# Will this change to a Trainium2 kernel pass its check?

The kernel runs 3 model parts in a row (pythia, phi, minicpm) on the 8 cores of one Trainium2 chip. It is written with Tile and Bass and kept as a source tree under src/, which a build step joins into one file. The check builds it, runs it in the instruction-level simulator with the race detector on, and compares the outputs with a reference. The source before the change passes.

## The change

~~~diff
--- a/src/common/exchange.py
+++ b/src/common/exchange.py
@@ -44,6 +44,11 @@
     def gather(self, flow, there, here, word, **sizes):
         self._broadcast(flow, there, here, repeat=word, sizes=sizes)
     def arrive(self, flow, *buffers):
+        if getattr(self, "diag", False):
+            for _ in range(7):
+                self.cc.wait_inc(flow.slot, 2, block_collective=True)
+            self.cc.wait_inc(flow.slot, flow.broadcast - 14, acquire=list(buffers), block_collective=True)
+            return
         self.cc.wait_inc(flow.slot, flow.broadcast, acquire=list(buffers))
     def reader(self, inst):
         return free_of(self.tc, inst, self.triggers, "the arrivals cover the data")
--- a/src/minicpm/config.py
+++ b/src/minicpm/config.py
@@ -21,7 +21,7 @@
 SCALE = 0.102062073
 Q = Chunks.every(10, KD)
 GATE_UP = Chunks(*((t, t + 3) for t in range(0, 18, 3)), (18, KD))
-GATED = 2
+GATED = 1
 DOWN = Chunks((0, 1), (1, 2), (2, 4), (4, 5))
 DOWN_EARLY = 3
 ROW_GC = 0
--- a/src/minicpm/front.py
+++ b/src/minicpm/front.py
@@ -65,6 +65,7 @@
 def send_new_latent(k):
     _to_sequences(k, k.kvrecv, k.kvsend)
 def send_queries(k):
+    k.xch.diag = True
     _to_sequences(k, k.qrecv, k.qsend)
 def second_cache(k):
     k.stream.run("minicpm_second_cache", loads.second_cache(k), row=SHORT)
--- a/src/phi/down.py
+++ b/src/phi/down.py
@@ -37,6 +37,8 @@
 def send_first(k):
     first = k.heir.x.shape[0]
     for tokens in (slice(0, first), slice(first, P)):
+        k.xch.diag = False
         scatter_partial(k, 0, tokens)
+    k.xch.diag = True
     k.xch.settle_broadcasts()
 
--- a/src/phi/out.py
+++ b/src/phi/out.py
@@ -22,6 +22,7 @@
 def sum0(k):
     pair_sum(k, k.rows_of[0].mine, k.recv[0][:], k.two[:], k.total[:, 0, :], letter="p")
 def send(k):
+    k.xch.diag = False
     scatter_partial(k, 1)
 def root0(k):
     to_root(k, 0)
~~~

## Review

The diff changes arrive in src/common/exchange.py so that, while diag is set, one wait on flow.slot becomes seven waits of 2 and a last wait of flow.broadcast minus 14. This look, from that hunk, asks how flow.broadcast is set and who increments flow.slot.

~~~text
$ cat -n src/common/exchange.py | sed -n '1,80p'
1	from contextlib import contextmanager
2	from concourse import bass
3	from src.common.base import BF16, CORES, D, ENG, GROUPS, P
4	from src.common.order import free_of
5	from src.common.routes import arms
6	class Flow:
7	    def __init__(self, slot):
8	        self.slot = slot
9	        self.broadcast = 0
10	        self.pieces = 0
11	class Exchange:
12	    def __init__(self, tc, arena):
13	        self.tc, self.nc, self.arena, self.cc, self.ranks, self.triggers = tc, tc.nc, arena, None, {}, []
14	    def open(self, shared, flows, counted=1, own_barrier=False):
15	        self.collective = self.tc.collective(
16	            replica_groups=GROUPS, shared_outs=shared, sems=flows + counted, alternate_barrier_sems=own_barrier
17	        )
18	        self.cc = self.collective.__enter__()
19	        self.slots = list(self.cc.sems)
20	        self.spare = [self.slots.pop() for _ in range(counted)]
21	        self.sent = self.spare.pop() if counted else None
22	        self.triggers, self.sources, self.told, self.counted = [], [], 0, 0
23	    def close(self):
24	        assert not self.slots, "flows of the block that nothing uses"
25	        for view in self.sources:
26	            self.arena.check_view(view)
27	        self.collective.__exit__(None, None, None)
28	    @contextmanager
29	    def block(self, shared, flows, **kind):
30	        self.open(shared, flows, **kind)
31	        yield self
32	        self.close()
33	    def flow(self):
34	        return Flow(self.slots.pop(0))
35	    def _broadcast(self, flow, there, here, **word):
36	        flow.broadcast += self.cc.remote_dma_broadcast_einops(
37	            there, here, remote_sem=flow.slot, local_sem=self.sent, **word
38	        )
39	        self.triggers.append(self.cc.last_trigger)
40	        self.sources.append(here)
41	        self.counted += 1
42	    def scatter(self, flow, there, here, word, **sizes):
43	        self._broadcast(flow, there, here, rearrange=word, sizes=sizes)
44	    def gather(self, flow, there, here, word, **sizes):
45	        self._broadcast(flow, there, here, repeat=word, sizes=sizes)
46	    def arrive(self, flow, *buffers):
47	        self.cc.wait_inc(flow.slot, flow.broadcast, acquire=list(buffers))
48	    def reader(self, inst):
49	        return free_of(self.tc, inst, self.triggers, "the arrivals cover the data")
50	    def _send(self, flow, there, here, arm, target, counted=True):
51	        self.cc.remote_dma(
52	            there, here, remote_sem=flow.slot, local_sem=self.sent if counted else None, pid=arm.chip[target].pnc,
53	            routing_id=arm.chip[target].rid, dma_engine_mask=arm.mask(arm.rank, target),
54	        )
55	    def swap(self, flow, there, here, shared):
56	        for arm in arms(self.tc, ENG.Pool):
57	            other = arm.rank ^ 1
58	            self._send(flow, there(arm.rank), here(arm.rank), arm, other)
59	            self.cc.wait_inc(flow.slot, arm.engines(other, arm.rank), acquire=[shared])
60	    def give(self, flow, there, here, gives):
61	        for arm in arms(self.tc, ENG.Pool):
62	            other = arm.rank ^ 1
63	            if gives(arm.rank):
64	                self._send(flow, there, here, arm, other, counted=False)
65	            else:
66	                self.cc.wait_inc(flow.slot, arm.engines(other, arm.rank), acquire=[there])
67	    def to_root(self, sends, arrived=(), last=False):
68	        self.sources += [here for _, pieces in sends for _, here in pieces(0)]
69	        for arm in arms(self.tc, ENG.Pool):
70	            for flow, pieces in sends if arm.rank else ():
71	                for there, here in pieces(arm.rank):
72	                    self._send(flow, there, here, arm, 0)
73	            if arm.rank == 0:
74	                for flow, buffers in arrived:
75	                    pieces = flow.pieces + sum(len(to(0)) for of, to in sends if of is flow)
76	                    self.cc.wait_inc(flow.slot, pieces * arm.arrivals(), acquire=buffers)
77	            if last:
78	                told = self.told + sum(len(to(0)) for _, to in sends)
79	                self._settle(told * arm.engines(arm.rank, 0) if arm.rank else 0)
80	        for flow, pieces in sends:
~~~

Lines 36 to 47 show flow.broadcast as a running sum of what remote_dma_broadcast_einops returns, and arrive waiting that sum with acquire. Line 37 names flow.slot as remote_sem. settle_broadcasts was not in those lines. This look, following the to_root lines on, asks what settle_broadcasts waits and whether another method waits on a flow's slot.

~~~text
$ cat -n src/common/exchange.py | sed -n '80,140p'
80	        for flow, pieces in sends:
81	            flow.pieces += len(pieces(0))
82	            self.told += len(pieces(0))
83	    def all_to_root(self, flow, pieces, masks, arrived):
84	        self.sources += [here for _, here in pieces(0)]
85	        union = 0
86	        for mask in masks:
87	            union |= mask
88	        for arm in arms(self.tc, ENG.Pool):
89	            root = arm.chip[0]
90	            transfers = [
91	                bass.RemoteDMATransfer(
92	                    dma_engine_mask=mask, srcs=[bass.Src(here)],
93	                    dsts=[bass.Dst(there, rid=root.rid, pnc=root.pnc, write_sem=flow.slot.sem)],
94	                )
95	                for mask, (there, here) in zip(masks, pieces(arm.rank))
96	            ]
97	            self.cc.remote_dma_fused(transfers, local_sem=self.sent)
98	            if arm.rank == 0:
99	                self.cc.wait_inc(flow.slot, CORES * sum(mask.bit_count() for mask in masks), acquire=[arrived])
100	            self._settle((self.told * arm.engines(arm.rank, 0) if arm.rank else 0) + union.bit_count())
101	    def settle_broadcasts(self):
102	        assert not self.told
103	        count = self.counted * self.nc.gpsimd.remote_dma_broadcast_local_sem_inc
104	        self.cc.wait_inc(self.sent, count, acquire_for_writing=self.sources)
105	        self.sent, self.sources, self.counted = self.spare.pop(), [], 0
106	    def _settle(self, told):
107	        count = self.counted * self.nc.gpsimd.remote_dma_broadcast_local_sem_inc + told
108	        self.cc.wait_inc(self.sent, count, acquire_for_writing=self.sources, block_collective=True)
109	    def rank(self, queue):
110	        if queue not in self.ranks:
111	            self.ranks[queue] = queue.partition_id()
112	        return self.ranks[queue]
113	    def store(self, queue, out, here, row=None):
114	        return queue.dma_start(out=out, in_=here, cond=self.rank(queue) == 0, max_dma_last_dim=row)
115	def all_to_all(k, there, here, word, **sizes):
116	    flow = k.xch.flow()
117	    k.xch.scatter(flow, there, here, word, **sizes)
118	    k.xch.arrive(flow, there)
119	def all_gather(k, whole, parts, word):
120	    flow = k.xch.flow()
121	    for there, here in parts:
122	        k.xch.gather(flow, there, here, word)
123	    k.xch.arrive(flow, whole)
124	def hand_on(k, flow, x, mine):
125	    k.xch.gather(flow, x.rearrange("p (r f) -> p r f", r=CORES), mine, "R p f -> S p R f")
126	    k.xch.arrive(flow, x)
127	class Rows:
128	    def __init__(self, whole):
129	        self.whole = whole
130	        self.slots = whole.rearrange("p (r f) -> p r f", r=CORES)
131	    def store(self, xch, queue, out):
132	        return xch.store(queue, out, self.whole, row=2048)
133	class GatheredRows(Rows):
134	    def __init__(self, k, tiles, n):
135	        super().__init__(k.nc.dram_tensor(f"{k.NAME}_rows{n}", [P, D], BF16)[:, :])
136	        self.tiles, self.n = tiles, n
137	    @property
138	    def mine(self):
139	        return self.tiles[self.n][:]
140	    def pieces(self, a, b):
~~~

The diff switches diag on in send_queries and send_first and off in send and send_first. This look, from the arrive method in the diff, asks which callers of arrive, Exchange, send_queries, send_first, GATED and diag the whole of src/ holds, so that the calls under diag can be listed.

~~~text
$ grep -rnE '\.arrive\(|Exchange\(|send_queries|send_first|GATED|diag\b|front\.send|out\.send|settle_broadcasts' src
src/pythia/down.py:68:        k.xch.settle_broadcasts()
src/common/partials.py:6:    k.xch.arrive(flow, recv[tokens])
src/common/layer.py:10:        self.stream, self.xch, self.hands = Stream(tc), Exchange(tc, arena), Handshake(tc)
src/common/exchange.py:101:    def settle_broadcasts(self):
src/common/exchange.py:118:    k.xch.arrive(flow, there)
src/common/exchange.py:123:    k.xch.arrive(flow, whole)
src/common/exchange.py:126:    k.xch.arrive(flow, x)
src/phi/down.py:37:def send_first(k):
src/phi/down.py:41:    k.xch.settle_broadcasts()
src/phi/layer.py:7:from src.phi.down import down_section, send_first
src/phi/layer.py:69:    send_first(k)
src/minicpm/config.py:24:GATED = 2
src/minicpm/front.py:67:def send_queries(k):
src/minicpm/front.py:86:    send_queries(k)
src/minicpm/plan.py:4:    B, BL, C, DOWN, DOWN_EARLY, FL, GATE_UP, GATED, H, HE, HL, HQ, KT_F, KV, NB, NL, Q, QW, REM, ROT, ROW, ROW_END, ST,
src/minicpm/plan.py:17:        "wg", lambda n: [P, 2, n, FL], lambda load: f"{'gate' if load < GATED else 'keys'} ffn",
src/minicpm/loads.py:4:    C, DOWN, DOWN_EARLY, FL, GATE_UP, GATED, KT_F, Q, QW, ROW_COS, ROW_GC, ROW_SIN,
src/minicpm/loads.py:32:    return gate_up(k, range(GATED))
src/minicpm/loads.py:34:    return gate_up(k, range(GATED, len(GATE_UP) - 1))
~~~

The grep lists arrive in src/common/partials.py:6 and exchange.py:118, 123 and 126, and send_queries at src/minicpm/front.py:86 and send_first at src/phi/layer.py:69. GATED sits in plan.py:17 and loads.py:32 to 34. This look, from the front.py hunk, asks what send_queries sends and what is sent before it.

~~~text
$ cat -n src/minicpm/front.py | sed -n '36,100p'
36	        out = k.whole16("w_uk", c)[0:HE, 0 : HL * P].rearrange("e (h c) -> e h c", c=P)
37	        turn(k, [(out[:, h, :], k.wuk[:, c, HE * h : HE * h + HE]) for h in range(HL)])
38	        k.copy_words("va"[c], k.wukt[:, :, c, :], out)
39	def project_queries(k, tiles):
40	    for t in tiles:
41	        n, at = Q.find(t)
42	        for h in range(HL):
43	            col, end = QW * at + HQ * h, k.wq[n].shape[1]
44	            window = k.wq[n][:, col : min(col + P, end)]
45	            out = k.whole("queries")[0 : window.shape[1], B * h : B * h + B]
46	            k.mm(out, window, k.xt[:, t, :], start=t == 0 and h == 0)
47	def queries_to_sbuf(k):
48	    heads = lambda ap: ap.rearrange("p (h b) -> p h b", b=B)
49	    q = k.whole("queries")[0:HQ, 0 : HL * B]
50	    k.mul("v", heads(k.qt[:]), heads(q), k.rat[:].unsqueeze(1).to_broadcast([HQ, HL, B]))
51	def absorb_w_uk(k):
52	    dst = k.qsend[:, 0 : HL * ROW].rearrange("b (h c) -> b h c", c=ROW)
53	    where = [(0, 0), (0, 1), (0, 2), (1, 0), (1, 1)]
54	    outs = [k.whole("absorbed", bank)[GROUPS[g], 0:C] for bank, g in where]
55	    rope = k.whole("rope")[0:B, 0 : HL * ROT].rearrange("b (h r) -> b h r", r=ROT)
56	    for h in range(HL):
57	        k.mm(outs[h], k.qt[0:HE, B * h : B * h + B], k.wukt[:, h].rearrange("e n c -> e (n c)"), start=True)
58	    for h in range(HL):
59	        k.mm(rope[:, h, :], k.qt[64:96, B * h : B * h + B], k.rope[64:96, :], start=h == 0)
60	    for h, (bank, _) in enumerate(where):
61	        k.copy("va"[bank], dst[:, h, 0:C], outs[h])
62	    k.copy("a", dst[:, :, C:ROW], rope)
63	def _to_sequences(k, there, here):
64	    all_to_all(k, there[:], here[:], "R (S i) f -> S (R i) f", i=BL)
65	def send_new_latent(k):
66	    _to_sequences(k, k.kvrecv, k.kvsend)
67	def send_queries(k):
68	    _to_sequences(k, k.qrecv, k.qsend)
69	def second_cache(k):
70	    k.stream.run("minicpm_second_cache", loads.second_cache(k), row=SHORT)
71	def ready(k):
72	    fills(k)
73	    rope_constants(k)
74	    transpose_w_uk(k)
75	    new_latent_constants(k)
76	    late_constants(k)
77	def begin(k):
78	    transpose_x(k)
79	def project(k):
80	    project_queries(k, range(KD))
81	    rms_to_columns(k)
82	    project_new_latent(k)
83	    send_new_latent(k)
84	    queries_to_sbuf(k)
85	    absorb_w_uk(k)
86	    send_queries(k)
87	def keys(k):
88	    rot_transposes(k, 0)
89	    left = rot_evacuations(k, 0, "va")
90	    k.stream.run("minicpm_main", loads.other_gates(k), left)
91	    rot_transposes(k, 1)
92	    early_latents(k, range(3))
93	    new_latent_rows(k)
~~~

In exchange.py lines 101 to 108 settle_broadcasts waits on self.sent, while arrive waits on flow.slot with no block_collective flag before the change. This look, from wait_inc and block_collective in the diff, asks where lib/concourse defines both.

~~~text
$ grep -rnE 'def wait_inc|block_collective|def remote_dma_broadcast_einops|remote_dma_broadcast_remote_sem_inc|remote_dma_broadcast_local_sem_inc' lib/concourse
(library or docs, not printed)
~~~

Lines 63 to 68 and 79 to 86 of front.py show send_queries calling _to_sequences, which scatters and then arrives on qrecv through all_to_all. The grep pointed to lib/concourse/tile.py:727 to 806 for wait_inc. This look asks how targets add up and which waits order readers.

~~~text
$ cat -n lib/concourse/tile.py | sed -n '727,806p'
(library or docs, not printed)
~~~

The same grep pointed to tile.py:607, in the text on tokens, blocking waits and slots. This look asks what the library states of the order between waits that block Pool and sends still to be issued.

~~~text
$ cat -n lib/concourse/tile.py | sed -n '590,668p'
(library or docs, not printed)
~~~

The wait_inc text in tile.py says that a wait with block_collective=True holds its collective's later sends, signals and waits, that the group deadlocks when one of the held sends is part of the awaited set or when a peer cannot send what the wait counts without first having such a send, and that the call declares what the slot will gain. The open hazards are partial waits met by any sender, held later sends and the memory behind GATED. This look, from the partial waits of 2, asks where the documents treat such counts.

~~~text
$ grep -rnE '[Ss]emaphore race|different increments|SemaphoreRace|semaphore_race|sem_race|ambiguous|racy wait|which increment|any of the increments' docs
(library or docs, not printed)
~~~

The waits of 2 in the diff can likely be met by several senders, which may matter for a semaphore race. This look asks where lib/concourse names a semaphore race or a wait that is met by increments from unordered senders.

~~~text
$ grep -rnE '[Ss]emaphore race|SemaphoreRace|semaphore_race|sem_race|racy wait|which increment|different increments|partial (count|wait)|intermediate (value|count)|race.detect' lib/concourse
(library or docs, not printed)
~~~

The docs grep returned no rule on partial waits, and the lib grep pointed to lib/concourse/race_detector.pyi:42 for the SemaphoreRace class, so the question stays open. This look, from that line, asks which conditions the stub states for a semaphore race and whether it mentions a count below the total of several senders.

~~~text
$ cat -n lib/concourse/race_detector.pyi | sed -n '1,70p'
(library or docs, not printed)
~~~

GATED in plan.py:17 selects between a gate ffn and a keys ffn place, and diag stays set after send_queries. This look asks which places, loads, readers of wg and later sends in src/minicpm the two changes touch.

~~~text
$ grep -rnE 'ffn|keys\b.*=|gates\(|all_to_all|hand_on|all_gather|scatter_partial|k\.wg\b|gate_up\(|GATE_UP\b|to_root' src/minicpm
src/minicpm/mix.py:2:from src.common.exchange import all_gather
src/minicpm/mix.py:6:from src.minicpm.ffn import clear_gate_slots, load_silu_table, residual
src/minicpm/mix.py:22:    all_gather(k, k.mrecv[:], [(k.mrecv[:], k.mixrow[0::8, :])], "R p f -> S (R p) f")
src/minicpm/mix.py:53:    all_gather(k, flat(k.x2t[:]), [(flat(k.x2t[:]), flat(k.x2s[0::2]))], "R p f -> S (R p) f")
src/minicpm/config.py:23:GATE_UP = Chunks(*((t, t + 3) for t in range(0, 18, 3)), (18, KD))
src/minicpm/layer.py:8:from src.minicpm.ffn import ffn
src/minicpm/layer.py:24:    k.stream.run("minicpm_gate", first_gates(k))
src/minicpm/layer.py:32:    STAGES |= {"att0": att0, "att1": att1, "att2": att2, "values": values, "mix": mix, "x2": await_x2, "ffn": ffn}
src/minicpm/front.py:2:from src.common.exchange import all_to_all
src/minicpm/front.py:64:    all_to_all(k, there[:], here[:], "R (S i) f -> S (R i) f", i=BL)
src/minicpm/front.py:90:    k.stream.run("minicpm_main", loads.other_gates(k), left)
src/minicpm/plan.py:4:    B, BL, C, DOWN, DOWN_EARLY, FL, GATE_UP, GATED, H, HE, HL, HQ, KT_F, KV, NB, NL, Q, QW, REM, ROT, ROW, ROW_END, ST,
src/minicpm/plan.py:16:    **GATE_UP.tiles(
src/minicpm/plan.py:17:        "wg", lambda n: [P, 2, n, FL], lambda load: f"{'gate' if load < GATED else 'keys'} ffn",
src/minicpm/plan.py:20:    **DOWN.tiles("wd", lambda n: [P, n, D], lambda load: f"{'att2' if load < DOWN_EARLY else 'values'} ffn"),
src/minicpm/plan.py:21:    **{f"wdl{n}": held([P, D // 2], "values ffn") for n in range(2)},
src/minicpm/plan.py:22:    "wdr": held([REM, D], "values ffn"),
src/minicpm/plan.py:25:    "gmt": held([P, KD], "meet ffn"),
src/minicpm/plan.py:26:    "s4": held([P, B], "ready ffn"),
src/minicpm/plan.py:38:    "inbox": held([P, D + CORES * NB], "meet ffn"),
src/minicpm/plan.py:39:    "xs": held([B, NL], "meet ffn"),
src/minicpm/plan.py:48:    "qsend": held([B, HL * ROW], "project ffn"),
src/minicpm/plan.py:49:    "kvsend": held([B, KV], "project ffn"),
src/minicpm/plan.py:77:    "mixrow": held([P, 640], "values ffn"),
src/minicpm/plan.py:79:    "part": held([P, NL], "mix ffn"),
src/minicpm/plan.py:80:    "x2s": held([B, KD, B], "mix ffn"),
src/minicpm/plan.py:81:    "h2t": held([P, KD, B], "ffn"),
src/minicpm/plan.py:82:    "sq2": held([P, KD, B], "ffn"),
src/minicpm/plan.py:83:    "sqs": held([P, B], "ffn"),
src/minicpm/plan.py:84:    "r2": held([P, 1], "ffn", F32),
src/minicpm/plan.py:85:    "gz": held([P, 224], "values ffn", F32),
src/minicpm/plan.py:86:    "hid": held([P, 224], "ffn"),
src/minicpm/plan.py:87:    "hidt": held([P, KT_F, B], "ffn"),
src/minicpm/plan.py:88:    "hidr": held([REM, B], "ffn"),
src/minicpm/plan.py:89:    "psend": held([P, CORES, NB], "ffn"),
src/minicpm/plan.py:90:    "fin": held([P, NB], "ffn"),
src/minicpm/attention.py:31:            keys = k.rott[rows, 4 * i : 4 * i + 4, :].rearrange("p n s -> p (n s)")
src/minicpm/attention.py:32:            k.mm(scores_bank(k, pair, g)[64 * s : 64 * s + 64, :], k.qr[rows, i, :], keys, start=True)
src/minicpm/ffn.py:2:from src.common.exchange import all_to_all
src/minicpm/ffn.py:6:from src.minicpm.config import B, DOWN, EPS, GATE_UP, KT_F, NB, NL, OUT_ENGINES, REM
(56 lines in all)
~~~

The stub lines 41 to 42 name SemaphoreRace but state no rule for it. The grep shows mix.py:22 and 53 gathering, and plan.py:17 with layer.py:24 and front.py:90 moving gate load 1 by one bound. This look, from SemaphoreRace, asks whether lib text rules on waits met by unordered increments.

~~~text
$ grep -rnE 'SemaphoreRace\b|(increment|sender|arrival|signal)s?\b.{0,50}(unordered|not ordered|ambiguous|any order|concurrent|make up the count)|(unordered|ambiguous|concurrent)\b.{0,50}(increment|semaphore|wait)|make up the count' lib/concourse
(library or docs, not printed)
~~~

The last result showed no lib text that states when SemaphoreRace is raised. The detector's rule, the memory behind GATED and the phi order therefore stay open. The question for the run is whether a wait of 2 on a slot with several senders is reported.

## Verdict

1. The change: under diag, arrive (exchange.py:46-47) replaces one non-executing marker for flow.broadcast by seven executing Pool waits of 2 and a last one of flow.broadcast minus 14, which alone carries acquire. 2. Data: the declared gains still sum to flow.broadcast, since wait_inc declares gains, so readers of qrecv or mrecv likely remain behind the full count. The broadcast's value was not read; a value under 14 would leave a negative wait. 3. Deadlock: all_to_all (115-118) and all_gather (119-123) issue their sends before arrive, so those waits hold no send of their own set. Other Pool work behind them was not read and is open. 4. GATED: plan.py:17 ties gate load 1 to the keys place, and loads.py:32-34 split the loads at the same bound; layer.py:24 and front.py:90 run them. The placed bytes were not read, so this is open but likely consistent. 5. Phi: diag is off around the scatters and on after send_first; which later arrivals it touches was not read. 6. Heaviest risk: front.py:67-68 and, with diag left on, mix.py:22 and 53 send to flow.slot from several cores (remote_sem, line 37). The old total needs every increment. A wait of 2 can be met by whichever sender lands first, and nothing read orders the senders. The detector has a SemaphoreRace class; its rule was not found, so it is weighed as likely firing.

Forecast: semaphore race.

## The check

~~~text
tile_stack_pythia_phi_minicpm_b.py: 48 modules, 2695 lines
E   concourse.bass_interp.WorkerRaceCondition: Worker process crashed during simulation: 1 (exit code 1), 5 (exit code 1), 7 (exit code 1), 8 (exit code 1)
E   Worker 1 raised bass_rust.SemaphoreRace: Pool (I-8002) waits for semaphore $124 collective_7_88 >= 82, which can be met by core 1 (I-7997) (incremented it to 82) and also by core 0 (I-7997) (incremented it to 88): on hardware the wait may pass after either.
E   (The other workers' errors are in this exception's `raised`, and on stderr.)
1 failed
~~~

## Finding the cause

The run answered that a wait of the collective at 82 can be met by core 1 (82) or core 0 (88), a SemaphoreRace. This look, from that message, asks what check.log adds on the instructions I-8002 and I-7997 and on source lines under src/.

~~~text
$ grep -rnE 'I-8002|I-7997|src/|raised|Race' check.log
30:bass_rust.SemaphoreRace: Pool (I-8002) waits for semaphore $124 collective_7_88 >= 82, which can be met by core 7 (I-7997) (incremented it to 82) and also by core 6 (I-7997) (incremented it to 86): on hardware the wait may pass after either.
44:bass_rust.SemaphoreRace: Pool (I-8002) waits for semaphore $124 collective_7_88 >= 82, which can be met by core 6 (I-7997) (incremented it to 82) and also by core 7 (I-7997) (incremented it to 86): on hardware the wait may pass after either.
58:bass_rust.SemaphoreRace: Pool (I-8002) waits for semaphore $124 collective_7_88 >= 82, which can be met by core 1 (I-7997) (incremented it to 82) and also by core 0 (I-7997) (incremented it to 88): on hardware the wait may pass after either.
72:bass_rust.SemaphoreRace: Pool (I-8002) waits for semaphore $124 collective_7_88 >= 82, which can be met by core 1 (I-7997) (incremented it to 82) and also by core 4 (I-7997) (incremented it to 88): on hardware the wait may pass after either.
86:E   concourse.bass_interp.WorkerRaceCondition: Worker process crashed during simulation: 1 (exit code 1), 5 (exit code 1), 7 (exit code 1), 8 (exit code 1)
87:E   Worker 1 raised bass_rust.SemaphoreRace: Pool (I-8002) waits for semaphore $124 collective_7_88 >= 82, which can be met by core 1 (I-7997) (incremented it to 82) and also by core 0 (I-7997) (incremented it to 88): on hardware the wait may pass after either.
88:E   (The other workers' errors are in this exception's `raised`, and on stderr.)
~~~

The diff turns diag on in send_first at the end of src/phi/down.py. This look, from src/phi/layer.py:69 in the grep, asks which phi arrivals follow send_first.

~~~text
$ cat -n src/phi/layer.py | sed -n '30,90p'
30	    transpose_qk(k, 0)
31	    products.take(4)
32	    scores(k, 0)
33	    softmax(k, 0)
34	    products.take(8)
35	    transpose_p(k, 0)
36	    products.rest()
37	def up(k):
38	    k.stream.run("phi_out", [*w_down(k, range(DOWN_EARLY, len(DOWN))), *w_o(k)])
39	    k.up_todo = products = up_steps(k, 18)
40	    finish_qkv(k, 1)
41	    products.take(1)
42	    values(k, 0)
43	    products.take(2)
44	    transpose_qk(k, 1)
45	    transpose_mix(k, 0)
46	    products.take(2)
47	def up_more(k):
48	    products = k.up_todo
49	    scores(k, 1)
50	    softmax(k, 1)
51	    k.act.preload_act_table_set("gelu_apprx_tanh_and_others")
52	    products.take(4)
53	    transpose_p(k, 1)
54	    products.take(2)
55	    values(k, 1)
56	    products.take(2)
57	    transpose_mix(k, 1)
58	    share_rest(k, 1)
59	    products.rest()
60	    finish_up(k, 18)
61	def open_block(k):
62	    k.rows_of = [GatheredRows(k, k.own, tt) for tt in range(TT)]
63	    arrivals = [rows.whole for rows in k.rows_of] + [t[:] for t in (*k.recv, *k.mixR, *k.heir.arrivals())]
64	    k.xch.open(arrivals, TT + 3 + TT + 1 + k.heir.FLOWS, counted=2)
65	    k.rest_flows = [k.xch.flow() for _ in range(TT)]
66	    share_rest(k, 0)
67	def down0(k):
68	    down_section(k, 0)
69	    send_first(k)
70	class Phi(Layer):
71	    NAME = "phi"
72	    TILES, BANKS, SHARDS, WARM = plan.TILES, plan.BANKS, config.SHARDS, config.WARM
73	    STAGES = {"fetch": fetch, "hand": hand, "stats0": stats0, "turn0": turn0, "stats1": stats1, "turn1": turn1}
74	    STAGES |= {"totals": totals}
75	    STAGES |= {"qkv0": qkv0, "qkv1": qkv1, "up": up, "open": open_block, "up_more": up_more}
76	    STAGES |= {"down0": down0, "out0": out0, "down1": down1}
77	    STAGES |= {"sum0": sum0, "send": send, "root0": root0, "end": end, "closed": lambda k: None}
78	    STAGES |= {"store0": lambda k: store(k, 0), "store1": lambda k: store(k, 1)}
79	    def start(self):
80	        self.qkv_acc, self.scores_of, self.seen = {}, {}, {}
~~~

The earlier grep showed mix.py:22 and mix.py:53 gathering while diag stays on after send_queries. This look, from that grep, asks what stands around these gathers.

~~~text
$ cat -n src/minicpm/mix.py | sed -n '1,60p'
1	from src.common.base import CORES, F32, P
2	from src.common.exchange import all_gather
3	from src.common.pe import GROUPS
4	from src.minicpm.config import B, HE, HL, NL
5	from src.minicpm.loads import down_begin
6	from src.minicpm.ffn import clear_gate_slots, load_silu_table, residual
7	def apply_w_uv(k):
8	    ctx = k.ctxt[:].rearrange("p c i m -> p c (i m)")
9	    parts = [(0, range(HL)), (1, range(3)), (2, range(3, HL))]
10	    for bank, heads in parts:
11	        for c in range(2):
12	            for h in heads:
13	                for j in range(4):
14	                    r = 2 * j + min(bank, 1)
15	                    m, col = CORES * h + r, HE * (h - heads[0])
16	                    out = k.whole("heads", bank)[32 * j : 32 * j + 25, col : col + HE]
17	                    k.mm(out, ctx[:, c, m : m + 121 : 5], k.wuv[:, c, HL * r + h, :], start=h == heads[0] and c == 0)
18	    k.copy("a", k.mixrow[:, 0:NL], k.whole("heads", 0)[:, 0:NL])
19	    k.copy("a", k.mixrow[:, NL + 3 * HE :], k.whole("heads", 2)[:, 0 : 2 * HE])
20	    k.copy("v", k.mixrow[:, NL : NL + 3 * HE], k.whole("heads", 1)[:, 0 : 3 * HE])
21	def send_mix(k):
22	    all_gather(k, k.mrecv[:], [(k.mrecv[:], k.mixrow[0::8, :])], "R p f -> S (R p) f")
23	def transpose_mix(k):
24	    dst = k.mixt[:].bitcast(F32).rearrange("p c j (r i) -> p c j r i", r=CORES)
25	    for c in range(5):
26	        k.tr(k.whole16("mix", c)[:, 0:P], k.mrecv[:, c::5])
27	        src = k.whole("mix", c)[:, 0:64].rearrange("p (r j i) -> p j r i", r=CORES, j=4)
28	        k.copy("av"[c % 2], dst[:, c], src)
29	def _half(half):
30	    return slice(NL // 2 * half, NL // 2 * half + NL // 2)
31	def open_w_o(k):
32	    for half in range(2):
33	        k.mm(k.whole("w_o", half)[0:B, 0 : NL // 2], k.ident[0:B, 0:B], k.xs[:, _half(half)], start=True)
34	def apply_w_o(k):
35	    for c in range(5):
36	        for half in range(2):
37	            for j, rows in enumerate(GROUPS):
38	                out = k.whole("w_o", half)[rows, 0 : NL // 2]
39	                k.mm(out, k.mixt[:, c, j, :], k.wo[:, j, c, _half(half)], start=c == 0 and j > 0)
40	    for half, letter in enumerate("va"):
41	        k.copy(letter, k.part[:, _half(half)], k.whole("w_o", half)[:, 0 : NL // 2])
42	def transpose_x2(k):
43	    out = [k.whole("x2", h)[64 * h : 64 * h + B, 0 : 10 * B].rearrange("p (t b) -> p t b", b=B) for h in range(2)]
44	    for n in range(10):
45	        for h in range(2):
46	            t = 2 * n + h
47	            cols = k.part[:, t::10] if t < 10 else k.part[:, t : t + 10 * (B - 1) + 1 - 10 : 10]
48	            k.mm(out[h][0 : cols.shape[1], n, :], cols, k.s4[:], start=n == 0)
49	    k.copy("v", k.x2s[0:31, 0:10], out[0][0:31])
50	    return k.copy("a", k.x2s[0:31, 10:20], out[1][0:31])
51	def send_x2(k):
52	    flat = lambda ap: ap.rearrange("p t b -> p (t b)")
53	    all_gather(k, flat(k.x2t[:]), [(flat(k.x2t[:]), flat(k.x2s[0::2]))], "R p f -> S (R p) f")
54	def values(k):
55	    apply_w_uv(k)
56	    send_mix(k)
57	    k.stream.run("minicpm_down_begin", down_begin(k), load_silu_table(k))
58	def mix(k):
59	    k.wait("before the mix")
60	    clear_gate_slots(k)
~~~

check.log lines 30 to 87 show I-8002 as a wait at 82 whose first increments come from differing cores, and give no source line. In layer.py send_first ends stage down0, and send comes later. In mix.py, stage mix calls clear_gate_slots. This look, from that name, asks what it clears.

~~~text
$ cat -n src/minicpm/ffn.py | sed -n '1,75p'
1	from src.common.base import ACT, ALU, D, KD, P
2	from src.common.exchange import all_to_all
3	from src.common.norm import inverse_rms, sum_over
4	from src.common.pe import GROUPS
5	from src.common.reduce import pe_sum
6	from src.minicpm.config import B, DOWN, EPS, GATE_UP, KT_F, NB, NL, OUT_ENGINES, REM
7	COLUMNS = ((0, 192), (192, 192), (384, 192), (576, 224))
8	def _gate_up_bank(k, rows=slice(0, P)):
9	    return k.whole("gate_up")[rows, 0:448].rearrange("p (j n) -> p j n", j=2)
10	def clear_gate_slots(k):
11	    k.dve.memset(_gate_up_bank(k, slice(0, 96))[:, :, 192:224], 0.0)
12	def _x2t(k, half):
13	    return k.x2t[:, 10 * half : 10 * half + 10]
14	def load_silu_table(k):
15	    return k.act.activation(k.gz[:, 0:1], k.mhalf[:, 0:1], ACT.Silu)
16	def square_x2(k):
17	    for half in range(2):
18	        k.act.activation(k.sq2[:, 10 * half : 10 * half + 10], _x2t(k, half), ACT.Square)
19	def apply_g_m(k):
20	    for odd, lo, hi in ((0, 0, 2), (0, 2, 5), (1, 0, 5), (0, 5, 10), (1, 5, 10)):
21	        tiles = slice(2 * lo + odd, 2 * hi, 2)
22	        gain = k.gmt[:, tiles].unsqueeze(2).to_broadcast([P, hi - lo, B])
23	        k.mul("v", k.h2t[:, tiles, :], _x2t(k, odd)[:, lo:hi, :], gain)
24	def sum_of_squares(k):
25	    sum_over(k, k.sqs[:], k.sq2[:].rearrange("p t b -> p b t"))
26	def rms_of_x2(k):
27	    acc = k.whole("squares")[:, 0:1]
28	    for rows in GROUPS:
29	        k.mm(acc[rows, :], k.sqs[:], k.ones[:, 0:1], start=True)
30	    inverse_rms(k, k.r2[:], acc, D, EPS)
31	def gate_up(k, tiles):
32	    for t in tiles:
33	        for rows, (a, w) in zip(GROUPS, COLUMNS):
34	            out = _gate_up_bank(k, rows)[:, :, 0:w]
35	            k.mm(out, k.h2t[:, t, :], GATE_UP.of(k.wg, t, 2)[:, :, a : a + w], start=t == 0)
36	def gated_activation(k):
37	    gu = _gate_up_bank(k)
38	    k.act.activation(k.gz[:], gu[:, 0, :], ACT.Silu, scale=k.r2[:])
39	    k.dve.scalar_tensor_tensor(k.hid[:], gu[:, 1, :], k.r2[:], k.gz[:], ALU.mult, ALU.mult)
40	def hid_transposes(k):
41	    banks = [k.whole16("hid", g) for g in range(4)]
42	    last, rest = GROUPS[3], slice(KT_F * B, KT_F * B + B)
43	    k.tr(banks[3][0:REM, rest], k.hid[last, 192:224], k.ident[last, last])
44	    for t in range(KT_F):
45	        for rows, bank in zip(GROUPS, banks):
46	            k.tr(bank[rows, B * t : B * t + B], k.hid[rows, t : 192 : KT_F], k.ident[rows, rows])
47	    for g, (rows, bank) in enumerate(zip(GROUPS, banks)):
48	        k.copy_words("va"[g % 2], k.hidt[rows].rearrange("p t b -> p (t b)"), bank[rows, 0 : KT_F * B])
49	    k.copy_words("a", k.hidr[:], banks[3][0:REM, rest])
50	def residual(k):
51	    for g, rows in enumerate(GROUPS):
52	        k.mm(k.whole("out")[rows, 0:NB], k.s4[:], k.part[:, NB * g : NB * g + NB], start=True)
53	def down(k):
54	    parts = [(k.whole("down", n), *cores) for n, cores in enumerate(((0, 4), (4, 2), (6, 2)))]
55	    def tile_(hid, w, parts, first_core=0, start=False):
56	        w = w.rearrange("p (s n) -> p s n", n=NL)
57	        for bank, s, n in parts:
58	            s -= first_core
59	            for g, rows in enumerate(GROUPS):
60	                k.mm(bank[rows, 0 : n * NB], hid, w[:, s : s + n, NB * g : NB * g + NB], start=start)
61	    tile_(k.hidr[:], k.wdr[:], parts, start=True)
62	    for t in range(KT_F - 1):
63	        tile_(k.hidt[:, t, :], DOWN.of(k.wd, t), parts)
64	    last = k.hidt[:, KT_F - 1, :]
65	    tile_(last, k.wdl[0][:], parts[:1])
66	    tile_(last, k.wdl[1][:], parts[1:], first_core=4)
67	    for letter, (bank, s, n) in zip("vav", parts):
68	        k.copy(letter, k.psend[:, s : s + n].rearrange("p s n -> p (s n)"), bank[:, 0 : n * NB])
69	def send_shares(k):
70	    all_to_all(k, k.precv[:], k.psend[:], "R p S f -> S p R f")
71	def sum_shares(k):
72	    pe_sum(k, k.whole("out")[:, 0:NB], k.precv[:], group=False)
73	    k.copy("v", k.fin[:], k.whole("out")[:, 0:NB])
74	def send_out(k):
75	    columns = lambda rank, g: slice(NL * rank + NB * g, NL * rank + NB * g + NB)
~~~

The GATED bound in loads.py:32 and 34 moves one gate load to another stream run. This look, from that grep, asks what the first and the other gates load.

~~~text
$ cat -n src/minicpm/loads.py | sed -n '1,70p'
1	from src.common.base import D, P
2	from src.common.stream import load, one_each, row
3	from src.minicpm.config import (
4	    C, DOWN, DOWN_EARLY, FL, GATE_UP, GATED, KT_F, Q, QW, ROW_COS, ROW_GC, ROW_SIN,
5	)
6	def small(k):
7	    rows = [
8	        (k.rows[:, ROW_COS : ROW_COS + 16], k.ins["cos"][:, :]),
9	        (k.rows[:, ROW_SIN : ROW_SIN + 16], k.ins["sin"][:, :]),
10	        (k.rows[:, ROW_GC : ROW_GC + C], row(k.ins["g_c"][:])),
11	    ]
12	    columns = lambda name: k.ins[name][:].rearrange("(p t) -> p t", p=P)
13	    w_uk = load(k.wuk, (k.wuk[:], k.ins["w_uk"].rearrange("(p k) h e -> p k (h e)", p=P)))
14	    w_kv = load(k.wkv, (k.wkv[:], k.ins["w_kv"].rearrange("(p t) n -> p t n", p=P)))
15	    gains = one_each([k.gat, k.gmt], lambda n: columns(("g_a", "g_m")[n]))
16	    return [*gains, load(k.rows, *rows), w_uk, w_kv]
17	def long_rows(k, name, width, a, b, rows=slice(None)):
18	    return k.ins[name][rows, :].rearrange("(p t) n -> p (t n)", p=P)[:, a * width : b * width]
19	def w_q(k):
20	    return Q.loads(k.wq, lambda t, a, b: [(t[:], long_rows(k, "w_q", QW, a, b))])
21	def latents(k, i):
22	    source = k.ins["lat_past"].rearrange("b (p t) c -> b p (t c)", p=P)[i]
23	    return load(k.lat[i], (k.lat[i][:].rearrange("p t c -> p (t c)"), source))
24	def rope_keys(k, pair):
25	    source = k.ins["rot_past"][2 * pair : 2 * pair + 2].rearrange("b (p t) r -> (b p) (t r)", t=32)
26	    return load(k.rot[pair], (k.rot[pair][:].rearrange("p t r -> p (t r)"), source))
27	def gate_up(k, which):
28	    flat = lambda tile, j: tile[:, j].rearrange("p t n -> p (t n)")
29	    pieces = lambda t, a, b: [(flat(t, j), long_rows(k, name, FL, a, b)) for j, name in enumerate(("w_gate", "w_up"))]
30	    return GATE_UP.loads(k.wg, pieces, which)
31	def first_gates(k):
32	    return gate_up(k, range(GATED))
33	def other_gates(k):
34	    return gate_up(k, range(GATED, len(GATE_UP) - 1))
35	def w_down(k, which):
36	    pieces = lambda t, a, b: [(t[:].rearrange("p t n -> p (t n)"), long_rows(k, "w_down", D, a, b, slice(0, KT_F * P)))]
37	    return DOWN.loads(k.wd, pieces, which)
38	def early_cache(k):
39	    return [latents(k, 1), latents(k, 2)]
40	def first_cache(k):
41	    return [latents(k, 0), rope_keys(k, 0), rope_keys(k, 1)]
42	def second_cache(k):
43	    w_uv = load(k.wuv, (k.wuv[:], k.ins["w_uv"].rearrange("(p k) h e -> p k h e", p=P)))
44	    return [w_uv, *w_o(k), latents(k, 3)]
45	def w_o(k):
46	    rows = k.ins["w_o"].rearrange("(j q c) n -> q j (c n)", j=4, c=5)
47	    return [load(k.wo, *((k.wo[:, j].rearrange("p c n -> p (c n)"), rows[:, j]) for j in range(4)))]
48	def down_early(k):
49	    return w_down(k, range(DOWN_EARLY))
50	def down_begin(k):
51	    rest = load(k.wdr, (k.wdr[:], k.ins["w_down"][KT_F * P :, :]))
52	    tiles = k.ins["w_down"][0 : KT_F * P, :].rearrange("(p t) n -> p t n", p=P)
53	    last = one_each(k.wdl, lambda n: tiles[:, KT_F - 1, D // 2 * n : D // 2 * n + D // 2])
54	    return [*gate_up(k, [len(GATE_UP) - 1]), rest, *w_down(k, range(DOWN_EARLY, len(DOWN))), *last]
~~~

The layer.py:24 line of the earlier grep runs the first gates. This look, from that line, asks which stage of minicpm runs the first gates.

~~~text
$ cat -n src/minicpm/layer.py | sed -n '1,50p'
1	from src.common.base import BANK, BF16, CORES, D, KD, P
2	from src.common.layer import Layer
3	from src.common.stream import SHORT
4	from src.minicpm import config, plan
5	from src.minicpm.attention import att0, att1, att2
6	from src.minicpm.config import B
7	from src.minicpm.constants import double_angles
8	from src.minicpm.ffn import ffn
9	from src.minicpm.front import (
10	    begin, keys, project, ready, rms_of_x, second_cache, squares_of_x,
11	)
12	from src.minicpm.loads import early_cache, first_cache, first_gates, small, w_q
13	from src.minicpm.mix import await_x2, mix, values
14	def meet(k):
15	    k.stream.run("minicpm_small", small(k))
16	def hand(k):
17	    double_angles(k)
18	    k.stream.run("minicpm_queries", w_q(k), row=SHORT)
19	def early(k):
20	    k.stream.run("minicpm_early_cache", early_cache(k), row=SHORT)
21	def fetch(k):
22	    k.stream.run("minicpm_first_cache", first_cache(k), row=SHORT)
23	def gate(k):
24	    k.stream.run("minicpm_gate", first_gates(k))
25	class MiniCPM(Layer):
26	    NAME = "minicpm"
27	    TILES, BANKS, SHARDS, WARM = plan.TILES, plan.BANKS, config.SHARDS, config.WARM
28	    FLOWS = config.FLOWS
29	    STAGES = {"meet": meet, "early": early, "fetch": fetch, "hand": hand, "more": second_cache, "gate": gate}
30	    STAGES |= {"ready": ready, "start": begin}
31	    STAGES |= {"squares": squares_of_x, "rms": rms_of_x, "project": project, "keys": keys}
32	    STAGES |= {"att0": att0, "att1": att1, "att2": att2, "values": values, "mix": mix, "x2": await_x2, "ffn": ffn}
33	    def start(self):
34	        self.banks = [self.bank("whole", [P, BANK], at=n) for n in range(8)]
35	        self.banks16 = [b[:].bitcast(BF16) for b in self.banks]
36	    def arrivals(self):
37	        return self.kvrecv, self.qrecv, self.inbox
38	    @property
39	    def x(self):
40	        return self.inbox[0:B, 0:D]
41	    @property
42	    def mrecv(self):
43	        return self.inbox[:, 0:640]
44	    @property
45	    def x2t(self):
46	        return self.inbox[:, 640 : 640 + KD * B].rearrange("p (t b) -> p t b", b=B)
47	    @property
48	    def precv(self):
49	        return self.inbox[:, D:].rearrange("p (s n) -> p s n", s=CORES)
50	    @property
~~~

The diff toggles diag in src/phi, where send and send_first call scatter_partial. This look, from the arrive callers of the earlier grep, asks which modules in the whole of src/ call all_gather, all_to_all, hand_on and scatter_partial.

~~~text
$ grep -rnE 'all_gather\(|all_to_all\(|hand_on\(|scatter_partial\(|block_collective|xch\.diag|"diag"' src
src/pythia/down.py:80:        hand_on(k, flow, rows.whole, mine(k, i))
src/common/exchange.py:47:        if getattr(self, "diag", False):
src/common/exchange.py:49:                self.cc.wait_inc(flow.slot, 2, block_collective=True)
src/common/exchange.py:50:            self.cc.wait_inc(flow.slot, flow.broadcast - 14, acquire=list(buffers), block_collective=True)
src/common/exchange.py:113:        self.cc.wait_inc(self.sent, count, acquire_for_writing=self.sources, block_collective=True)
src/common/exchange.py:120:def all_to_all(k, there, here, word, **sizes):
src/common/exchange.py:124:def all_gather(k, whole, parts, word):
src/common/exchange.py:129:def hand_on(k, flow, x, mine):
src/phi/down.py:6:def scatter_partial(k, tt, tokens=slice(0, P)):
src/phi/down.py:40:        k.xch.diag = False
src/phi/down.py:41:        scatter_partial(k, 0, tokens)
src/phi/down.py:42:    k.xch.diag = True
src/phi/out.py:19:    hand_on(k, k.xch.flow(), k.heir.x[:], xs)
src/phi/out.py:25:    k.xch.diag = False
src/phi/out.py:26:    scatter_partial(k, 1)
src/minicpm/mix.py:22:    all_gather(k, k.mrecv[:], [(k.mrecv[:], k.mixrow[0::8, :])], "R p f -> S (R p) f")
src/minicpm/mix.py:53:    all_gather(k, flat(k.x2t[:]), [(flat(k.x2t[:]), flat(k.x2s[0::2]))], "R p f -> S (R p) f")
src/minicpm/front.py:64:    all_to_all(k, there[:], here[:], "R (S i) f -> S (R i) f", i=BL)
src/minicpm/front.py:68:    k.xch.diag = True
src/minicpm/ffn.py:70:    all_to_all(k, k.precv[:], k.psend[:], "R p S f -> S p R f")
~~~

ffn.py:10 to 11 clear a gate_up bank, not gate loads, and loads.py:27 to 34 use one bound for both load runs. Callers include hand_on at src/phi/out.py:19. This look, from that line, asks whether it runs under diag.

~~~text
$ cat -n src/phi/out.py | sed -n '1,60p'
1	from src.common.base import P
2	from src.common.exchange import hand_on
3	from src.common.reduce import pair_sum, pe_sum, split_sum
4	from src.phi.config import NL, TT
5	from src.phi.down import down_section, scatter_partial
6	def to_root(k, tt):
7	    rows = k.rows_of[tt]
8	    rows.keep(k.pool)
9	    k.xch.to_root([(k.root[tt], rows.pieces(0, NL))], [(k.root[tt], [rows.whole])])
10	def store(k, tt):
11	    k.rows_of[tt].store(k.xch, k.sp, k.out[tt * P : (tt + 1) * P, :])
12	def out0(k):
13	    k.xch.rank(k.act)
14	    k.act.preload_act_table_set("natural_log_exp_and_others")
15	    k.root = [k.xch.flow() for _ in range(TT)]
16	    xs = k.heir.xs[:]
17	    n = xs.shape[0]
18	    split_sum(k, xs, k.recv[0][0:n], k.two[0:n], k.total[0:n, 0, :])
19	    hand_on(k, k.xch.flow(), k.heir.x[:], xs)
20	def down1(k):
21	    down_section(k, 1)
22	def sum0(k):
23	    pair_sum(k, k.rows_of[0].mine, k.recv[0][:], k.two[:], k.total[:, 0, :], letter="p")
24	def send(k):
25	    k.xch.diag = False
26	    scatter_partial(k, 1)
27	def root0(k):
28	    to_root(k, 0)
29	def end(k):
30	    acc = k.heir.banks[k.bank_number("last_sum")][:, 0:NL]
31	    pe_sum(k, acc, k.recv[1][:], group=False, start=True)
32	    k.add("v", k.rows_of[1].mine, acc, k.total[:, 1, :])
33	    to_root(k, 1)
~~~

check.log:30 names I-8002 at semaphore $124 without a source line in the grep. This look, from that line, asks what trace of source lines or state check.log gives around the four reports.

~~~text
$ cat -n check.log | sed -n '1,60p'
1	INFO:   [cond-exclusive-waw] 8 predicated DRAM writes, 0 Sync edges downgraded to NoSync
2	INFO:   [tile-sched] seeded slot tags at schedule_block entry: 277
3	INFO: coresim phase load the stock activation tables: 0.79s wall, 0.56s cpu in this process
4	INFO: coresim shared blob: 0.08GiB/core x 8 cores = 0.63GiB (poisoned at alloc) less 0.24GiB of inputs used in place; top mems: pythia_w_up=0.01GiB, pythia_w_down=0.01GiB, phi_w_up=0.01GiB, phi_w_down=0.01GiB, minicpm_lat_past=0.00GiB, minicpm_w_up=0.00GiB, minicpm_w_gate=0.00GiB, minicpm_w_down=0.00GiB; the run needs 0.4GiB (extra 0.0GiB), 0.4GiB fits
5	INFO: coresim phase allocate and poison shared mems (87 mems): 0.66s wall, 4.84s cpu in this process
6	INFO: forking 8 workers as a tree
7	Worker: 1, cores: [0]
8	Worker: 2, cores: [1]
9	Worker: 3, cores: [2]
10	Worker: 4, cores: [3]
11	Worker: 5, cores: [4]
12	Worker: 6, cores: [5]
13	Worker: 7, cores: [6]
14	Worker: 8, cores: [7]
15	INFO: coresim phase fork 8 workers: 0.29s wall, 0.28s cpu in this process
16	INFO: coresim phase copy 0.3 GB of inputs into 8 cores (0.3 GB used in place): 0.07s wall, 0.11s cpu in this process
17	Worker 8 failed:
30	bass_rust.SemaphoreRace: Pool (I-8002) waits for semaphore $124 collective_7_88 >= 82, which can be met by core 7 (I-7997) (incremented it to 82) and also by core 6 (I-7997) (incremented it to 86): on hardware the wait may pass after either.
31	Worker 7 failed:
44	bass_rust.SemaphoreRace: Pool (I-8002) waits for semaphore $124 collective_7_88 >= 82, which can be met by core 6 (I-7997) (incremented it to 82) and also by core 7 (I-7997) (incremented it to 86): on hardware the wait may pass after either.
45	Worker 1 failed:
58	bass_rust.SemaphoreRace: Pool (I-8002) waits for semaphore $124 collective_7_88 >= 82, which can be met by core 1 (I-7997) (incremented it to 82) and also by core 0 (I-7997) (incremented it to 88): on hardware the wait may pass after either.
59	Worker 5 failed:
~~~

out.py:12 to 19 show hand_on in out0, after send_first set diag and before send clears it, so it too takes the split waits. check.log:30 to 58 give no source line. The patch asks whether one executed wait of the whole count cures the race.

The message names Pool instruction I-8002, a wait for collective_7_88 to reach 82, met by core 1 (increment to 82) or by core 0 (increment to 88); check.log:30 and 44 give cores 7 and 6 in both orders. In arrive, exchange.py:47-51 now execute waits of 2 on flow.slot while diag is set. Several cores send to that slot (remote_sem, line 37) and nothing orders their increments, so 82 is a part of the total that different senders can complete. Before, the marker asked for flow.broadcast, which needs every increment. Lines 48 and 49 of the change, the loop of seven waits of 2, set it off. The reported wait is likely in hand_on at phi/out.py:19, which runs under diag before the arrivals from minicpm/front.py:68 on; check.log names no source line.

~~~diff
--- a/src/common/exchange.py
+++ b/src/common/exchange.py
@@ -45,9 +45,7 @@
         self._broadcast(flow, there, here, repeat=word, sizes=sizes)
     def arrive(self, flow, *buffers):
         if getattr(self, "diag", False):
-            for _ in range(7):
-                self.cc.wait_inc(flow.slot, 2, block_collective=True)
-            self.cc.wait_inc(flow.slot, flow.broadcast - 14, acquire=list(buffers), block_collective=True)
+            self.cc.wait_inc(flow.slot, flow.broadcast, acquire=list(buffers), block_collective=True)
             return
         self.cc.wait_inc(flow.slot, flow.broadcast, acquire=list(buffers))
     def reader(self, inst):
~~~

The kernel likely passes: each executed wait under diag then asks for the whole of flow.broadcast, which needs all declared increments, and the sends of each set are issued before it. GATED stays at 1. An open risk is a later Pool instruction that some core needs before it can send.

~~~text
tile_stack_pythia_phi_minicpm_b.py: 48 modules, 2693 lines
Relative error of output 0 in the simulator: 3.905e-03
Relative error of output 1 in the simulator: 5.744e-03
Relative error of output 2 in the simulator: 7.361e-03
1 passed
~~~

## Why

With diag set, arrive in src/common/exchange.py executed seven Pool waits of 2 on flow.slot and a last one of flow.broadcast minus 14. The check raised SemaphoreRace: Pool I-8002 waited for collective_7_88 >= 82, which core 1 could meet (incrementing it to 82) and core 0 also (incrementing it to 88). Workers 7 and 8 named cores 6 and 7 in opposite orders. One executed wait of flow.broadcast in place of the eight, with the diag switches and GATED = 1 kept, passed. The output names no source line. In arrive, the split into partial counts failed, while asking for the whole flow.broadcast held, both as the original non-executing marker and as one executed wait.

Read before the verdict: src/common/exchange.py:1-80, src/common/exchange.py:80-140, src/minicpm/front.py:36-100, lib/concourse/tile.py:727-806, lib/concourse/tile.py:590-668, lib/concourse/race_detector.pyi:1-70.
